# Will this change to a Trainium2 kernel pass its check?

The kernel runs 3 model parts in a row (pythia1b, helium, granmoe) on the 8 cores of one Trainium2 chip. It is written with Tile and Bass and kept as a source tree under src/, which a build step joins into one file. The check builds it, runs it in the instruction-level simulator with the race detector on, and compares the outputs with a reference. The source before the change passes.

## The change

~~~diff
--- a/src/common/rows.py
+++ b/src/common/rows.py
@@ -10,8 +10,8 @@
     there = evacuate.copy(k, nc.vector, bank, done, out, bank.b[0:Q, 0:2 * P * n].rearrange("p (t f) -> p t f", t=2))
     s.frees(done, *(own[j] for j in which))
     s.frees(there, rows)
-def send(k, dst, src):
-    k.x.send_home(dst[:, :, :, :], lambda r: [(dst[:, t, r], src[:, t, 0]) for t in range(2)])
+def send(k, dst, src, cols=slice(0, 256)):
+    k.x.send_home(dst[:, :, :, :], lambda r: [(dst[:, t, r, cols], src[:, t, 0, cols]) for t in range(2)])
 def store(k, engines, stores):
     for _ in k.x.at_home(*engines):
         for queue, rows, out in stores:
--- a/src/schedule.py
+++ b/src/schedule.py
@@ -19,7 +19,7 @@
     targets = [*k.py.recv[LATE], *k.py.recv[EARLY], *k.py.y, k.he.last_recv, k.he.recv, k.gr.recv, k.he.rows, k.py.rows[EARLY]]
     with tc.manual_schedule():
         k.nc.gpsimd.memset(k.gr.recv[:], 0.0)
-        k.x = Exchange(k, [t[:] for t in targets] + [k.py.late_rows[:, :, :, :]], 15)
+        k.x = Exchange(k, [t[:] for t in targets] + [k.py.late_rows[:, :, :, :]], 16)
         first_rows(k)
         attention_and_late_rows(k)
         late_exchange(k)
@@ -73,16 +73,17 @@
         fold.tile(k, s, LATE, 0)
     k.x.gather_tiles(p.y[0][:], p.own[LATE][0][:])
     with Section(k) as s:
+        up.tiles(k, s, EARLY, (3,))
         fold.tile(k, s, LATE, 1)
     k.x.gather_tiles(p.y[1][:], p.own[LATE][1][:])
     with Section(k) as s:
-        up.tiles(k, s, EARLY, (3, 4))
-        wait(k.nc.sync, k.mark["hid", EARLY, 4])
+        up.tiles(k, s, EARLY, (4, 5))
+        wait(k.nc.sync, k.mark["hid", EARLY, 5])
         k.stream.run(s, helium_load.gate_up(k, 1))
-        up.tiles(k, s, EARLY, (5, 6, 7))
+        up.tiles(k, s, EARLY, (6, 7))
         rows.turn(k, s, p.own[LATE], p.rows[LATE], (0, 1))
     with Section(k) as s:
-        down.tiles(k, s, EARLY, EVEN[:1])
+        down.tiles(k, s, EARLY, EVEN[:3])
         k.nc.scalar.preload_act_table(ACT.Sqrt)
 def helium(k):
     with Section(k) as s:
@@ -102,7 +103,7 @@
         k.stream.run(s, granmoe_load.projections(k))
         k.stream.run(s, granmoe_load.cache(k, "v"))
     with Section(k) as s:
-        down.tiles(k, s, EARLY, EVEN[1:2])
+        down.tiles(k, s, EARLY, EVEN[3:4])
         helium_down.tiles(k, s, range(8))
     k.x.send(k.he.last_recv[:], k.he.last[:], repeat="R p d t -> S p R d t")
     with Section(k) as s:
@@ -113,7 +114,7 @@
     p, he = k.py, k.he
     rows.send(k, p.late_rows, p.rows[LATE])
     with Section(k) as s:
-        down.tiles(k, s, EARLY, EVEN[2:])
+        down.tiles(k, s, EARLY, EVEN[4:])
     k.x.scatter_parts(p.recv[EARLY][0][:], p.part[EARLY][0][:])
     out = k.outs[0]
     rows.store(k, [ENG.SP], [(k.nc.sync, p.rows[LATE][:], out[192:384, 0:256]), (k.nc.sync, p.late_rows[:, :, 1:8], out[192:384, 256:])])
@@ -136,22 +137,24 @@
     k.x.scatter_parts(p.recv[EARLY][1][:], p.part[EARLY][1][:])
     with Section(k) as s:
         there = granmoe_scores.emit(k, s)
-        fold.tile(k, s, EARLY, 0)
-        warm.fill(k, s, 12)
+        folded = fold.tile(k, s, EARLY, 0)
+        warm.fill(k, s, 5)
+        rows.turn(k, s, p.own[EARLY], p.rows[EARLY], (0,), folded)
+        warm.fill(k, s, 3)
         there = granmoe_mix.turn(k, s, there)
         warm.fill(k, s, 5)
         there = granmoe_mix.values(k, s, there, new)
-        warm.fill(k, s, 5)
+    rows.send(k, p.rows[EARLY], p.rows[EARLY], slice(0, 128))
+    with Section(k) as s:
+        folded = fold.tile(k, s, EARLY, 1)
         output.project(k, s, there)
-        warm.fill(k, s, 8)
+        rows.turn(k, s, p.own[EARLY], p.rows[EARLY], (1,), folded)
     output.send(k)
+    rows.send(k, p.rows[EARLY], p.rows[EARLY], slice(128, 256))
 def ends(k):
     p = k.py
     with Section(k) as s:
-        there = fold.tile(k, s, EARLY, 1)
-        rows.turn(k, s, p.own[EARLY], p.rows[EARLY], (0, 1), there)
-    rows.send(k, p.rows[EARLY], p.rows[EARLY])
-    with Section(k) as s:
+        warm.fill(k, s, 16)
         output.finish(k, s)
     k.nc.scalar.dma_start(out=k.outs[2][:, :], in_=k.gr.rows[:])
     rows.store(k, [ENG.SP, ENG.Activation], [(k.nc.sync, k.he.rows[:], k.outs[1][:, :]), (k.nc.scalar, p.rows[EARLY][:], k.outs[0][0:192, :])])
~~~

## Review

The diff changes src/schedule.py around the EARLY sections, moves rows.turn and rows.send for p.rows[EARLY], and raises the count handed to Exchange from 15 to 16. Starting from that file: in what order do the sections, sends, scatters and waits stand before the change, and which names carry them?

~~~text
$ cat -n src/schedule.py | sed -n '1,80p'
1	from src.common import rows, setup, warm
2	from src.common.exchange import Exchange
3	from src.common.kernel import Kernel
4	from src.common.names import ACT, ENG
5	from src.common.order import Section, wait
6	from src.granmoe import keys, load as granmoe_load, mix as granmoe_mix, norm as granmoe_norm, output, project as granmoe_project
7	from src.granmoe import rotation, scores as granmoe_scores
8	from src.granmoe.plan import Plan as GranmoePlan
9	from src.helium import down as helium_down, fold as helium_fold, gate, load as helium_load, norm as helium_norm
10	from src.helium.plan import Plan as HeliumPlan
11	from src.pythia1b import down, fold, load, mix, norm, project, scores, tables, up
12	from src.pythia1b.config import EARLY, LATE
13	from src.pythia1b.plan import Plan as PythiaPlan
14	EVEN, ODD = range(0, 16, 2), range(1, 16, 2)
15	def run(tc, ins, outs):
16	    k = Kernel(tc, ins, outs)
17	    setup.place(k)
18	    k.py, k.he, k.gr = PythiaPlan(k), HeliumPlan(k), GranmoePlan(k)
19	    targets = [*k.py.recv[LATE], *k.py.recv[EARLY], *k.py.y, k.he.last_recv, k.he.recv, k.gr.recv, k.he.rows, k.py.rows[EARLY]]
20	    with tc.manual_schedule():
21	        k.nc.gpsimd.memset(k.gr.recv[:], 0.0)
22	        k.x = Exchange(k, [t[:] for t in targets] + [k.py.late_rows[:, :, :, :]], 15)
23	        first_rows(k)
24	        attention_and_late_rows(k)
25	        late_exchange(k)
26	        helium(k)
27	        granmoe(k)
28	        ends(k)
29	        k.x.close()
30	    k.arena.close()
31	def first_rows(k):
32	    weights = load.weights(k)
33	    setup.early(k)
34	    with Section(k) as s:
35	        load.rows(k, s)
36	        k.stream.batch(s, k.small[0], k.vectors[0].loads(), k.nc.scalar)
37	        small = k.vectors[1].loads() + load.angles(k) + granmoe_load.angles(k)
38	        k.stream.batch(s, k.small[1], small[:4], k.nc.sync)
39	        k.stream.run(s, weights[:4])
40	        k.stream.batch(s, k.small[1], small[4:], k.nc.sync)
41	        s.frees((k.small[1], k.small[1].n), *(t for t, _, _ in small))
42	        k.stream.run(s, weights[4:])
43	        k.nc.scalar.preload_act_table(ACT.Sqrt)
44	        norm.emit(k, s)
45	    load.residual(k)
46	    project.emit(k)
47	    rotation.emit(k)
48	def attention_and_late_rows(k):
49	    p = k.py
50	    with Section(k) as s:
51	        k.stream.run(s, helium_load.gate_up(k, 0))
52	        scores.emit(k, s)
53	        up.tiles(k, s, LATE, (0, 1, 2))
54	        mix.turn(k, s, LATE)
55	        up.tiles(k, s, LATE, (3,))
56	        mix.values(k, s, LATE)
57	        up.tiles(k, s, LATE, (4,))
58	        mix.turn(k, s, EARLY)
59	        up.tiles(k, s, LATE, (5,))
60	        mix.values(k, s, EARLY)
61	        up.tiles(k, s, LATE, (6, 7))
62	        s.frees(k.mark["scores"], p.q, p.k)
63	    with Section(k) as s:
64	        tables.residual(k, s)
65	    for j, which in enumerate((EVEN, ODD)):
66	        with Section(k) as s:
67	            down.tiles(k, s, LATE, which)
68	        k.x.scatter_parts(p.recv[LATE][j][:], p.part[LATE][j][:])
69	def late_exchange(k):
70	    p = k.py
71	    with Section(k) as s:
72	        up.tiles(k, s, EARLY, (0, 1, 2))
73	        fold.tile(k, s, LATE, 0)
74	    k.x.gather_tiles(p.y[0][:], p.own[LATE][0][:])
75	    with Section(k) as s:
76	        fold.tile(k, s, LATE, 1)
77	    k.x.gather_tiles(p.y[1][:], p.own[LATE][1][:])
78	    with Section(k) as s:
79	        up.tiles(k, s, EARLY, (3, 4))
80	        wait(k.nc.sync, k.mark["hid", EARLY, 4])
~~~

The order up to line 80 is printed: first_rows, attention_and_late_rows, late_exchange, helium, granmoe, ends, with Exchange built at line 22 with the count 15. The rest of the same file stands open: where do the old rows.turn, rows.send and rows.store of p.rows[EARLY] stand, and how many k.x exchanges follow line 80?

~~~text
$ cat -n src/schedule.py | sed -n '80,159p'
80	        wait(k.nc.sync, k.mark["hid", EARLY, 4])
81	        k.stream.run(s, helium_load.gate_up(k, 1))
82	        up.tiles(k, s, EARLY, (5, 6, 7))
83	        rows.turn(k, s, p.own[LATE], p.rows[LATE], (0, 1))
84	    with Section(k) as s:
85	        down.tiles(k, s, EARLY, EVEN[:1])
86	        k.nc.scalar.preload_act_table(ACT.Sqrt)
87	def helium(k):
88	    with Section(k) as s:
89	        gains = helium_norm.gains(k, s)
90	        total = helium_norm.squares(k, s)
91	        first = [gate.products(k, s, f, None if f else gains) for f in range(3)]
92	        root = helium_norm.root(k, s, total)
93	        for f, (bank, up) in enumerate(first):
94	            gate.finish(k, s, bank, f, up, root)
95	        gate.tiles(k, s, (3,), root)
96	    with Section(k) as s:
97	        gate.tiles(k, s, (4, 5, 6), root)
98	        keys.pad(k, s)
99	        k.stream.run(s, helium_load.down(k))
100	        k.stream.run(s, granmoe_load.output(k))
101	        k.stream.run(s, granmoe_load.cache(k, "k"))
102	        k.stream.run(s, granmoe_load.projections(k))
103	        k.stream.run(s, granmoe_load.cache(k, "v"))
104	    with Section(k) as s:
105	        down.tiles(k, s, EARLY, EVEN[1:2])
106	        helium_down.tiles(k, s, range(8))
107	    k.x.send(k.he.last_recv[:], k.he.last[:], repeat="R p d t -> S p R d t")
108	    with Section(k) as s:
109	        helium_down.tiles(k, s, range(8, 16))
110	        output.zeros(k, s)
111	    k.x.send(k.he.recv[:], k.he.part[:], rearrange="R p (S a) t -> S p R a t")
112	def granmoe(k):
113	    p, he = k.py, k.he
114	    rows.send(k, p.late_rows, p.rows[LATE])
115	    with Section(k) as s:
116	        down.tiles(k, s, EARLY, EVEN[2:])
117	    k.x.scatter_parts(p.recv[EARLY][0][:], p.part[EARLY][0][:])
118	    out = k.outs[0]
119	    rows.store(k, [ENG.SP], [(k.nc.sync, p.rows[LATE][:], out[192:384, 0:256]), (k.nc.sync, p.late_rows[:, :, 1:8], out[192:384, 256:])])
120	    with Section(k) as s:
121	        keys.pairs(k, s, range(12))
122	        down.tiles(k, s, EARLY, ODD[:2])
123	        folded = helium_fold.tiles(k, s)
124	        down.tiles(k, s, EARLY, ODD[2:5])
125	        h, squared = granmoe_norm.rows(k, s)
126	        down.tiles(k, s, EARLY, ODD[5:6])
127	        root = granmoe_norm.root(k, s, squared)
128	        there = granmoe_project.emit(k, s, h, root)
129	        rows.turn(k, s, he.own, he.rows, (0, 1), folded)
130	        down.tiles(k, s, EARLY, ODD[6:7])
131	    rows.send(k, he.rows, he.rows)
132	    with Section(k) as s:
133	        new, marks = granmoe_project.turn(k, s, there)
134	        down.tiles(k, s, EARLY, ODD[7:8])
135	        wait(k.nc.tensor, *marks)
136	    k.x.scatter_parts(p.recv[EARLY][1][:], p.part[EARLY][1][:])
137	    with Section(k) as s:
138	        there = granmoe_scores.emit(k, s)
139	        fold.tile(k, s, EARLY, 0)
140	        warm.fill(k, s, 12)
141	        there = granmoe_mix.turn(k, s, there)
142	        warm.fill(k, s, 5)
143	        there = granmoe_mix.values(k, s, there, new)
144	        warm.fill(k, s, 5)
145	        output.project(k, s, there)
146	        warm.fill(k, s, 8)
147	    output.send(k)
148	def ends(k):
149	    p = k.py
150	    with Section(k) as s:
151	        there = fold.tile(k, s, EARLY, 1)
152	        rows.turn(k, s, p.own[EARLY], p.rows[EARLY], (0, 1), there)
153	    rows.send(k, p.rows[EARLY], p.rows[EARLY])
154	    with Section(k) as s:
155	        output.finish(k, s)
156	    k.nc.scalar.dma_start(out=k.outs[2][:, :], in_=k.gr.rows[:])
157	    rows.store(k, [ENG.SP, ENG.Activation], [(k.nc.sync, k.he.rows[:], k.outs[1][:, :]), (k.nc.scalar, p.rows[EARLY][:], k.outs[0][0:192, :])])
~~~

Exchange is imported from src/common/exchange.py at line 2 of src/schedule.py and built with 15 at line 22. The change makes that 16 and adds one send. How does Exchange use the count, its semaphores and the waits of send_home, send, scatter_parts, gather_tiles and at_home?

~~~text
$ cat -n src/common/exchange.py | sed -n '1,75p'
1	from concourse.replica_groups import get_cc_xor_peer_info
2	from src.common.names import CORES, ENG
3	ALL = [list(range(CORES))]
4	ARMS = 128
5	class Exchange:
6	    def __init__(self, k, targets, slots):
7	        self.k = k
8	        self.guard = k.tc.collective(replica_groups=ALL, shared_outs=targets, sems=slots)
9	        self.cc = self.guard.__enter__()
10	        self.slot = 0
11	    def close(self):
12	        self.guard.__exit__(None, None, None)
13	    def send(self, dst, src, **pattern):
14	        sem = self.cc.sems[self.slot]
15	        self.slot += 1
16	        inc = self.cc.remote_dma_broadcast_einops(dst, src, remote_sem=sem, **pattern)
17	        self.cc.wait_inc(sem, inc, acquire=[dst])
18	    def scatter_parts(self, dst, src):
19	        self.send(dst, src, rearrange="R p S t -> S p R t")
20	    def gather_tiles(self, dst, src):
21	        self.send(dst, src, repeat="R p t -> S p R t")
22	    def send_home(self, whole, pairs):
23	        sem = self.cc.sems[self.slot]
24	        self.slot += 1
25	        for arm in self.k.tc.SwitchCoreId([ENG.Pool], n=ARMS):
26	            rank = arm.logical % CORES
27	            if rank:
28	                peer = get_cc_xor_peer_info(arm.logical, rank)
29	                for dst, src in pairs(rank):
30	                    self.cc.remote_dma(dst, src, remote_sem=sem, pid=peer.peer_pid, routing_id=peer.peer_routing_id, dma_engine_mask=peer.peer_dma_mask)
31	            else:
32	                masks = (get_cc_xor_peer_info(arm.logical + r, r).peer_dma_mask for r in range(1, CORES))
33	                self.cc.wait_inc(sem, len(pairs(1)) * sum(mask.bit_count() for mask in masks), acquire=[whole])
34	    def at_home(self, *engines):
35	        for arm in self.k.tc.SwitchCoreId(engines, n=ARMS):
36	            if arm.logical % CORES == 0:
37	                yield
~~~

Exchange takes one semaphore per send in call order; in send_home, lines 22 to 33, the wait_inc that acquires the whole tile stands in the arm of rank 0. Hazards: a sem index past the count, columns sent before their turn, and a second turn writing a tile already acquired. rows.send and rows.turn stand in src/common/rows.py of the diff: what columns do they write, and on which engine?

~~~text
$ cat -n src/common/rows.py | sed -n '1,25p'
1	from src.common import evacuate, transpose
2	from src.common.names import P
3	Q = 96
4	def turn(k, s, own, rows, which, *marks):
5	    nc, n = k.nc, len(which)
6	    bank = k.banks.next(s)
7	    pairs = [(bank.b[0:Q, P * (n * t + i):P * (n * t + i + 1)], own[j][:, Q * t:Q * (t + 1)]) for t in range(2) for i, j in enumerate(which)]
8	    done = transpose.into(k, bank, pairs, P, *marks)
9	    out = rows[:, :, 0, P * which[0]:P * (which[-1] + 1)]
10	    there = evacuate.copy(k, nc.vector, bank, done, out, bank.b[0:Q, 0:2 * P * n].rearrange("p (t f) -> p t f", t=2))
11	    s.frees(done, *(own[j] for j in which))
12	    s.frees(there, rows)
13	def send(k, dst, src):
14	    k.x.send_home(dst[:, :, :, :], lambda r: [(dst[:, t, r], src[:, t, 0]) for t in range(2)])
15	def store(k, engines, stores):
16	    for _ in k.x.at_home(*engines):
17	        for queue, rows, out in stores:
18	            queue.dma_start(out=out.rearrange("(t p) n -> p t n", p=Q), in_=rows.rearrange("p t r f -> p t (r f)"))
~~~

Lines 5 to 12 of rows.py show that turn writes columns P*first to P*(last+1) of slot 0 by nc.vector, then calls s.frees on own and rows. Section is imported from src/common/order.py at line 5 of src/schedule.py. What do Section, frees and wait there do to tiles at section end, and who waits for whom?

~~~text
$ cat -n src/common/order.py | sed -n '1,60p'
1	class Count:
2	    def __init__(self, tc, name):
3	        self.name, self.sem = name, tc.alloc_semaphore(name)
4	        self.n = 0
5	        self.entry = 0
6	        self.seen = {}
7	    def up(self, inst, after=None, by=1):
8	        if after is not None and after[1] > after[0].entry:
9	            inst.wait_op(after[0].sem, after[1] - after[0].entry, "sem-ge")
10	        inst.then_inc(self.sem, by)
11	        self.n += by
12	        return self, self.n
13	def wait(engine, *marks):
14	    for mark in marks:
15	        if mark is None:
16	            continue
17	        count, value = mark
18	        if value > count.entry and value > count.seen.get(engine, 0):
19	            engine.wait_ge(count.sem, value - count.entry)
20	            count.seen[engine] = value
21	class Section:
22	    def __init__(self, k):
23	        self.k, self.done, self.last, self.constants = k, {}, {}, {}
24	    def __enter__(self):
25	        for count in self.k.counts:
26	            count.entry = count.n
27	            count.seen = {}
28	        self.guard = self.k.tc.tile_critical(done=self.done)
29	        self.guard.__enter__()
30	        self.banks = {}
31	        self.k.section = self
32	        return self
33	    def frees(self, mark, *tensors):
34	        count, value = mark
35	        assert value > count.entry, "a mark from before this section"
36	        for t in tensors:
37	            before = self.last.get((t.name, count.name))
38	            self.last[t.name, count.name] = (count, max(value, before[1] if before else 0), t)
39	    def __exit__(self, *exc):
40	        if exc[0] is None:
41	            for bank in self.banks.values():
42	                if bank.free is not None and bank.free[1] > bank.free[0].entry:
43	                    self.frees(bank.free, bank.tensor)
44	            for count, value, t in self.last.values():
45	                self.done.setdefault((count.sem, value - count.entry), []).append(t[:])
46	            for count in self.k.counts:
47	                if count.n > count.entry:
48	                    self.done.setdefault((count.sem, count.n - count.entry), [])
49	            if self.done:
50	                self.done[next(iter(self.done))].extend(t[:] for t in self.constants.values())
51	            self.k.section = None
52	        return self.guard.__exit__(*exc)
~~~

Lines 13 to 20 of order.py skip a wait on a mark older than the section; lines 44 to 48 enter the section's own marks and freed tiles in done, the dict that line 28 hands to tile_critical. Tile placement is open: p.rows[EARLY], p.own, p.part and p.recv belong to PythiaPlan, imported from src/pythia1b/plan.py at line 13 of src/schedule.py. Where do these tiles lie and which share bytes?

~~~text
$ cat -n src/pythia1b/plan.py | sed -n '1,60p'
1	from src.common.names import BF, F32, P
2	from src.pythia1b.config import FF_TILES, HALF, K, Q, ROWS
3	class Plan:
4	    def __init__(self, k):
5	        a = k.arena.place
6	        self.w_k = a("early", 0, "w_k", [P, K, 256], BF, (0, 2))
7	        self.w_q = a("early", 8192, "w_q", [P, K, 256], BF, (0, 2))
8	        self.w_v = a("early", 16384, "w_v", [P, K, 256], BF, (0, 2))
9	        self.x = [a("early", 24576 + 4096 * i, f"x{i}", [P, 2048], BF, (0, 1)) for i in range(3)]
10	        self.xt = a("early", 36864, "xt", [P, K, ROWS], BF, (1, 2))
11	        self.ha = a("early", 49152, "ha", [P, K, ROWS], BF, (1, 2))
12	        self.hm = a("hm", 0, "hm", [P, K, ROWS], BF, (1, 6))
13	        self.w_o = a("mlp", 0, "w_o", [P, 2, 2048], BF, (0, 10))
14	        self.w_up = [a("mlp", 8192 * (1 + i), f"w_up{i}", [P, 4, 1024], BF, (0, 6)) for i in range(4)]
15	        self.w_down = [a("mlp", 8192 * (5 + i), f"w_down{i}", [P, 2, 2048], BF, (0, 10)) for i in range(4)]
16	        self.stats = a("att", 5376, "stats", [P, 3, 4, 6], F32, (1, 1))
17	        self.mv = a("att", 5664, "mv", [P, 3, 5], F32, (1, 1))
18	        self.soft = a("const", 1536, "soft", [Q, 4, 4], F32, (3, 4))
19	        self.bias = a("const", 1600, "bias_od", [P, 2], F32, (0, 11))
20	        self.xc = a("att", 2304, "xc", [P, 3, 256], BF, (1, 6))
21	        self.angles = [a("att", 1536 + 384 * i, f"angles{i}", [P, 3, 64], BF, (0, 1)) for i in range(2)]
22	        self.xct = a("att", 0, "xct", [P, 2, ROWS], BF, (0, 11))
23	        self.cos = a("att", 3840, "cos", [64, ROWS], BF, (0, 2))
24	        self.sin = a("att", 4608, "sin", [64, ROWS], BF, (0, 2))
25	        self.k = a("att", 5376, "k", [P, 2, ROWS], BF, (2, 4))
26	        self.q = a("att", 6912, "q", [P, 2, ROWS], BF, (2, 4))
27	        self.v = a("att", 8448, "v", [P, 3, 256], BF, (2, 4))
28	        self.turn = a("att", 9984, "turn", [64, 2, ROWS], F32, (2, 2))
29	        self.p = [a("att", 9984 + 768 * i, f"p{i}", [Q, ROWS], BF, (3, 4)) for i in range(4)]
30	        self.pt = [a("att", 3840, "pt_early", [P, 2, HALF], BF, (4, 4)), a("att", 13056, "pt_late", [P, 3, HALF], BF, (4, 4))]
31	        self.mix = [a("att", 1536, "mix_early", [P, 2, HALF], BF, (4, 10)), a("att", 4608, "mix_late", [P, 2, HALF], BF, (4, 5))]
32	        self.hid = [[a("hid", 3072 * (1 - h) + 384 * f, f"hid{h}{f}", [P, HALF], BF, (4, 5) if h else (6, 10)) for f in range(FF_TILES)] for h in range(2)]
33	        self.part = [[a("part", 3072 * j, f"part{h}{j}", [P, 8, HALF], BF, (5, 6) if h else (7, 11)) for j in range(2)] for h in range(2)]
34	        self.recv = [None, [a("late", 3072 * j, f"recv1{j}", [P, 8, HALF], BF, (0, 6)) for j in range(2)]]
35	        self.recv[0] = [a(*at, f"recv0{j}", [P, 8, HALF], BF, life) for j, (at, life) in enumerate(((("att", 2304), (7, 11)), (("early", 8192), (10, 11))))]
36	        self.y = [a("late", 6144 + 3072 * j, f"y{j}", [P, 8, HALF], BF, (0, 10)) for j in range(2)]
37	        self.own = [[a("small", 6144 + 768 * (1 - h) + 384 * j, f"own{h}{j}", [P, HALF], BF, (5, 11)) for j in range(2)] for h in range(2)]
38	        self.rows = [a("early", 49152, "rows0", [Q, 2, 8, 256], BF, (10, 11)), a("small", 8448, "rows1", [Q, 2, 1, 256], BF, (6, 11))]
39	        self.late_rows = k.nc.dram_tensor("late_rows", [Q, 2, 8, 256], BF)
~~~

plan.py line 38 puts rows0 at early 49152 with 8192 bytes from [Q, 2, 8, 256] BF, life (10, 11), and a send into it now stands ahead of output.project. From the place calls there: which tiles of the other plans in src lie in region early, small or att, over which offsets and lives?

~~~text
$ grep -rnE 'a\("(early|small)"|a\(\*at|"att", 2304|def place|sems\b|k\.x\.|rows\.send|"early": ' src
src/schedule.py:29:        k.x.close()
src/schedule.py:68:        k.x.scatter_parts(p.recv[LATE][j][:], p.part[LATE][j][:])
src/schedule.py:74:    k.x.gather_tiles(p.y[0][:], p.own[LATE][0][:])
src/schedule.py:77:    k.x.gather_tiles(p.y[1][:], p.own[LATE][1][:])
src/schedule.py:107:    k.x.send(k.he.last_recv[:], k.he.last[:], repeat="R p d t -> S p R d t")
src/schedule.py:111:    k.x.send(k.he.recv[:], k.he.part[:], rearrange="R p (S a) t -> S p R a t")
src/schedule.py:114:    rows.send(k, p.late_rows, p.rows[LATE])
src/schedule.py:117:    k.x.scatter_parts(p.recv[EARLY][0][:], p.part[EARLY][0][:])
src/schedule.py:131:    rows.send(k, he.rows, he.rows)
src/schedule.py:136:    k.x.scatter_parts(p.recv[EARLY][1][:], p.part[EARLY][1][:])
src/schedule.py:153:    rows.send(k, p.rows[EARLY], p.rows[EARLY])
src/common/arena.py:8:    "early": 61440,
src/common/arena.py:28:    def place(self, region, at, name, shape, dtype, phases):
src/common/setup.py:4:def place(k):
src/common/rows.py:14:    k.x.send_home(dst[:, :, :, :], lambda r: [(dst[:, t, r], src[:, t, 0]) for t in range(2)])
src/common/rows.py:16:    for _ in k.x.at_home(*engines):
src/common/exchange.py:8:        self.guard = k.tc.collective(replica_groups=ALL, shared_outs=targets, sems=slots)
src/common/exchange.py:14:        sem = self.cc.sems[self.slot]
src/common/exchange.py:23:        sem = self.cc.sems[self.slot]
src/pythia1b/plan.py:6:        self.w_k = a("early", 0, "w_k", [P, K, 256], BF, (0, 2))
src/pythia1b/plan.py:7:        self.w_q = a("early", 8192, "w_q", [P, K, 256], BF, (0, 2))
src/pythia1b/plan.py:8:        self.w_v = a("early", 16384, "w_v", [P, K, 256], BF, (0, 2))
src/pythia1b/plan.py:9:        self.x = [a("early", 24576 + 4096 * i, f"x{i}", [P, 2048], BF, (0, 1)) for i in range(3)]
src/pythia1b/plan.py:10:        self.xt = a("early", 36864, "xt", [P, K, ROWS], BF, (1, 2))
src/pythia1b/plan.py:11:        self.ha = a("early", 49152, "ha", [P, K, ROWS], BF, (1, 2))
src/pythia1b/plan.py:20:        self.xc = a("att", 2304, "xc", [P, 3, 256], BF, (1, 6))
src/pythia1b/plan.py:35:        self.recv[0] = [a(*at, f"recv0{j}", [P, 8, HALF], BF, life) for j, (at, life) in enumerate(((("att", 2304), (7, 11)), (("early", 8192), (10, 11))))]
src/pythia1b/plan.py:37:        self.own = [[a("small", 6144 + 768 * (1 - h) + 384 * j, f"own{h}{j}", [P, HALF], BF, (5, 11)) for j in range(2)] for h in range(2)]
src/pythia1b/plan.py:38:        self.rows = [a("early", 49152, "rows0", [Q, 2, 8, 256], BF, (10, 11)), a("small", 8448, "rows1", [Q, 2, 1, 256], BF, (6, 11))]
src/granmoe/output.py:21:    k.x.send_home(recv[:], lambda r: [(recv[:, r], recv[:, 0])])
src/granmoe/plan.py:15:        self.kt = a("early", 0, "g_kt", [P, PAIRS, KEYS], BF, (9, 10))
src/granmoe/plan.py:16:        self.y1 = a("early", 14336, "g_y1", [P, K, ROWS], BF, (10, 11))
src/granmoe/plan.py:17:        self.sq = a("early", 14720, "g_sq", [P, K, ROWS], BF, (10, 10))
src/granmoe/plan.py:18:        self.h = a("early", 15104, "g_h", [P, K, ROWS], BF, (10, 10))
src/granmoe/plan.py:19:        self.root = a("early", 15488, "g_root", [P, ROWS], F32, (10, 10))
src/granmoe/plan.py:20:        self.qkv = a("early", 15584, "g_qkv", [P, 2, ROWS], BF, (10, 10))
src/granmoe/plan.py:21:        self.qb = a("early", 15680, "g_qb", [P, PAIRS * 52], BF, (10, 10))
src/granmoe/plan.py:22:        self.vn = a("early", 16928, "g_vn", [ROWS, 64], BF, (10, 10))
src/granmoe/plan.py:23:        self.p = a("early", 17056, "g_p", [48, KEYS], BF, (10, 10))
src/granmoe/plan.py:24:        self.pt = a("early", 17728, "g_pt", [P, 3, 48], BF, (10, 10))
(58 lines in all)
~~~

The grep shows g_y1, g_sq, g_h, g_root, g_qkv, g_qb, g_vn, g_p and g_pt at early 14336 to 17728, below rows0 at 49152; eighteen of its 58 lines were cut, so overlap stays open. src/granmoe/output.py line 21 holds another send_home. What does output.project wait for, now that its mark there comes from the earlier section?

~~~text
$ cat -n src/granmoe/output.py | sed -n '1,50p'
1	from src.common import evacuate, fold, matmul, transpose
2	from src.common.names import ALU, P
3	from src.common.order import wait
4	from src.granmoe.config import K, RESIDUAL, ROWS
5	def zeros(k, s):
6	    nc, p = k.nc, k.gr
7	    k.mark["qb0"] = k.dve.up(nc.vector.memset(p.qb[:], 0.0))
8	    k.mark["mix0"] = k.dve.up(nc.vector.memset(p.mix[:], 0.0))
9	    s.frees(k.mark["qb0"], p.qb)
10	    s.frees(k.mark["mix0"], p.mix)
11	def project(k, s, there):
12	    nc, p = k.nc, k.gr
13	    bank = k.banks.next(s)
14	    for d in range(K):
15	        done = matmul.group(k, bank, bank.f[:, ROWS * d:ROWS * (d + 1)], [(p.w_o[:, g, P * d:P * (d + 1)], p.mix[:, g, :]) for g in range(2)], there)
16	    sent = evacuate.copy(k, nc.vector, bank, done, p.recv[:, 0], bank.f[:, 0:K * ROWS])
17	    s.frees(done, p.mix, p.w_o)
18	    s.frees(sent, p.recv)
19	def send(k):
20	    recv = k.gr.recv
21	    k.x.send_home(recv[:], lambda r: [(recv[:, r], recv[:, 0])])
22	def finish(k, s):
23	    nc, p = k.nc, k.gr
24	    bank = k.banks.next(s)
25	    done = fold.parts(k, bank, bank.f[:, 0:K * ROWS], [p.recv[:, r, :] for r in range(8)])
26	    wait(nc.vector, done)
27	    summed = bank.f[:, 0:K * ROWS].rearrange("p (c b) -> p c b", c=K)
28	    bank.free = there = k.dve.up(nc.vector.scalar_tensor_tensor(out=p.y2[:], in0=summed, scalar=RESIDUAL, in1=p.y1[:], op0=ALU.mult, op1=ALU.add))
29	    s.frees(done, p.recv)
30	    s.frees(there, p.y1, p.y2)
31	    bank = k.banks.next(s)
32	    turned = transpose.into(k, bank, [(bank.b[0:ROWS, P * c:P * (c + 1)], p.y2[:, c, :]) for c in range(K)], P, there)
33	    there = evacuate.copy(k, nc.vector, bank, turned, p.rows[:], bank.b[0:ROWS, :])
34	    s.frees(turned, p.y2)
35	    s.frees(there, p.rows)
~~~

output.py lines 13 to 18 pass the mark there to matmul.group over p.mix, so the order across sections rests on what frees p.mix and on the section entry. Exchange lines 8, 16, 30 and 33 call collective, remote_dma_broadcast_einops, remote_dma and wait_inc. Where in lib/concourse are these, with shared_outs and the sems limit?

~~~text
$ grep -rnE 'def (remote_dma|wait_inc|collective|remote_dma_broadcast_einops|tile_critical)\b|shared_outs|remote_sem_count|acquire=|class .*Collective' lib/concourse
(library or docs, not printed)
~~~

The grep pointed to bass.py 811, integration.py 7088 and uses of acquire in several lib kernels; the definition of wait_inc for the tile collective was cut or absent. The section split between values and output.project decides more: does src/granmoe/mix.py, imported in src/schedule.py, free p.mix under the mark that writes it?

~~~text
$ cat -n src/granmoe/mix.py | sed -n '1,60p'
1	from src.common import evacuate, transpose
2	from src.common.names import P
3	from src.common.order import wait
4	from src.granmoe.config import PAIRS, ROWS
5	TILES = [(0, 128), (1, 128), (2, 65)]
6	def turn(k, s, there):
7	    nc, p = k.nc, k.gr
8	    bank = k.banks.next(s)
9	    pairs = [(bank.b[0:n, 48 * j:48 * j + 48], p.p[:, P * j:P * j + n]) for j, n in TILES]
10	    done = transpose.into(k, bank, pairs, 48, there)
11	    evacuate.copy(k, nc.vector, bank, done, p.pt[:, 0:2, :], bank.b[:, 0:96])
12	    there = evacuate.copy(k, nc.vector, bank, done, p.pt[0:65, 2, :], bank.b[0:65, 96:144])
13	    s.frees(done, p.p)
14	    s.frees(there, p.pt)
15	    return there
16	def values(k, s, there, new):
17	    nc, p = k.nc, k.gr
18	    bank = k.banks.next(s)
19	    wait(nc.tensor, bank.free, there, new)
20	    for i in range(PAIRS):
21	        for j, n in TILES:
22	            v = p.v[j][0:n, 2 * i:2 * i + 2, :].rearrange("p b e -> p (b e)")
23	            inst = nc.tensor.matmul(bank.f[:, 4 * i:4 * i + 4], lhsT=v, rhs=p.pt[0:n, j, 4 * i:4 * i + 4], start=j == 0, stop=j == 2)
24	    done = k.pe.up(inst)
25	    wait(nc.vector, done, k.mark["mix0"])
26	    for d in range(2):
27	        r = slice(64 * d, 64 * d + 64)
28	        src = bank.f[r, 0:48].rearrange("p (i d g) -> p g i d", d=2, g=2)[:, :, :, d]
29	        there = k.dve.up(nc.vector.tensor_copy(out=p.mix[r].rearrange("p g (i d) -> p g i d", d=2)[:, :, :, d], in_=src))
30	    bank.free = there
31	    s.frees(done, p.pt, *p.v)
32	    s.frees(there, p.mix)
33	    return there
~~~

mix.py line 32 frees p.mix under the mark of line 29, so order.py line 45 carries p.mix into the next section. Open is rows0: the whole tile is acquired at the first send, then turned and sent again. For the Tile collective that exchange.py lines 8, 16, 30 and 33 call, which lib lines define acquire?

~~~text
$ grep -rnE '^class TileCollectiveContext|^ +def (remote_dma|wait_inc|collective)\(|[Aa]cquire.*(twice|again|once|own|remote|peer|order)|sems (must|at most|exceed)|len\(sems\)|MAX_.*SEM' lib/concourse
(library or docs, not printed)
~~~

The printed lines of the grep gave no cap that 16 semaphores would break, and no definition of acquire. The earlier grep pointed to collective in integration.py line 7088. Do the lines there say what shared_outs and acquire require when a shared tile is written locally between two sends?

~~~text
$ cat -n lib/concourse/kernels/custom_comms/integration.py | sed -n '7088,7167p'
(library or docs, not printed)
~~~

The lines of integration.py describe another collective and do not say what acquire or shared_outs require for a local write between two sends, so that point stays open and weighs against the answer. The offsets, columns, frees and the order of the sends were read. Does the check bear out the answer passes?

## Verdict

1. The change splits the turn and send of p.rows[EARLY] into columns 0:128 and 128:256, moves output.project into a second section, shifts up and down tiles, and raises the count to 16. 2. Before, one section turned both halves and one send followed. 3. Semaphores: exchange.py lines 14 and 23 take a new index per send, so the two sends share no semaphore. Printed lines of schedule.py and output.py make twelve old sends, with one more now; the grep was cut, but the count also rises by one. 4. Columns: rows.py line 9 turns exactly the half that each send takes. Line 12 frees rows under the vector mark, and order.py line 45 puts it in done before the send. 5. output.project with an older mark: order.py line 18 skips the wait, but mix.py line 32 frees p.mix, likely enough for the section entry. 6. Memory: rows0 lies at early 49152, life (10, 11). The granmoe tiles printed lie lower; cut lines leave the rest open. In the order of the text both sends come after the scatter of line 136. 7. The risk that weighs most is the second turn writing a tile already acquired whole and read by the first send. Slot 0 columns 128:256 touch neither the bytes read by send one nor the peers' slots 1 to 7. The library rule for this was not read, so it stays open. 8. Deadlock: in exchange.py lines 25 to 33 the wait_inc stands in the home core's arm, and the peers' arms hold sends and no wait_inc.

Forecast: passes.

## The check

~~~text
tile_stack_pythia1b_helium_granmoe.py: 49 modules, 1349 lines
Relative error of output 0 in the simulator: 4.121e-03
Relative error of output 1 in the simulator: 4.896e-03
Relative error of output 2 in the simulator: 4.998e-03
1 passed
~~~

## What the pass rests on

The check passed, with output 0 at a relative error of 4.121e-03. In schedule.py of the diff both turns now follow their fold inside one section and take folded as the mark, and fold is imported from src/pythia1b at line 11. Which mark does fold.tile return, and what does it free?

~~~text
$ cat -n src/pythia1b/fold.py | sed -n '1,40p'
1	from src.common import evacuate, fold
2	from src.pythia1b.config import HALF, columns
3	def tile(k, s, half, j):
4	    p = k.py
5	    bank = k.banks.next(s)
6	    recv, out = p.recv[half][j], p.own[half][j]
7	    done = fold.parts(k, bank, bank.f[:, 0:HALF], [recv[:, r, :] for r in range(8)])
8	    there = evacuate.add_tensor(k, bank, done, out[:], bank.f[:, 0:HALF], p.xct[:, j, columns(half)], p.bias[:, j:j + 1])
9	    s.frees(done, recv)
10	    s.frees(there, out, p.bias, p.xct)
11	    return there
~~~

fold.py shows that evacuate.add_tensor writes own and gives the returned mark there; the printed lines did not name its engine. rows.py line 8 passes the mark to transpose.into, from src/common/transpose.py. Does transpose.into wait on its marks on the tensor engine, and what else does it wait for before the transposes read own?

~~~text
$ cat -n src/common/transpose.py | sed -n '1,30p'
1	from src.common.order import wait
2	def into(k, bank, pairs, rows, *marks):
3	    nc = k.nc
4	    wait(nc.tensor, bank.free, *marks)
5	    for out, in_ in pairs:
6	        inst = nc.tensor.transpose(out, in_, k.use(k.ident)[0:rows, 0:rows])
7	    return k.pe.up(inst)
~~~

fold.py line 8 calls evacuate.add_tensor, and both rows.turn and fold.tile take their evacuation from src/common/evacuate.py by the import lines. Which engine runs add_tensor, which count carries its mark, and which marks do the evacuations set on the bank that a later bank.next or wait may reuse?

~~~text
$ cat -n src/common/evacuate.py | sed -n '1,40p'
1	from src.common.names import ACT, ALU
2	from src.common.order import wait
3	def copy(k, engine, bank, ready, out, in_):
4	    wait(engine, ready)
5	    if engine is k.nc.scalar:
6	        bank.free = k.act.up(engine.copy(out=out, in_=in_))
7	    else:
8	        bank.free = k.dve.up(engine.tensor_copy(out=out, in_=in_))
9	    return bank.free
10	def add_column(k, engine, bank, ready, out, in_, column):
11	    wait(engine, ready)
12	    if engine is k.nc.scalar:
13	        bank.free = k.act.up(engine.activation(out=out, in_=in_, func=ACT.Identity, bias=column, scale=1.0))
14	    else:
15	        bank.free = k.dve.up(engine.tensor_scalar_add(out, in_, column))
16	    return bank.free
17	def add_tensor(k, bank, ready, out, in_, other, column=None):
18	    nc = k.nc
19	    wait(nc.vector, ready)
20	    if column is None:
21	        inst = nc.vector.tensor_tensor(out=out, in0=in_, in1=other, op=ALU.add)
22	    else:
23	        inst = nc.vector.scalar_tensor_tensor(out=out, in0=in_, scalar=column, in1=other, op0=ALU.add, op1=ALU.add)
24	    bank.free = k.dve.up(inst)
25	    return bank.free
26	def add_then_scale(k, bank, ready, out, in_, column, factor):
27	    wait(k.nc.vector, ready)
28	    bank.free = k.dve.up(k.nc.vector.tensor_scalar(out=out, in0=in_, scalar1=column, scalar2=factor, op0=ALU.add, op1=ALU.mult))
29	    return bank.free
~~~

transpose.py line 4 waits on nc.tensor for bank.free and the given marks; evacuate.py lines 19 to 24 write own on nc.vector under k.dve, the mark that fold.tile returns. The change now puts fold, output.project and the turn of tile 1 in one section. Does the check fail when the turn no longer takes that mark?

The mark folded guards p.own[EARLY][1]: nc.vector writes it in evacuate.add_tensor, and nc.tensor reads it in transpose.into within the same section, where a wait comes from the marks handed over. Line 4 of transpose.py then waits for bank.free alone, which need not cover the fold. The matmuls of output.project between them take time but likely give no order from nc.vector to nc.tensor. Without the mark the transposes should read own01 unordered with its write, as a data race.

~~~diff
--- a/src/schedule.py
+++ b/src/schedule.py
@@ -148,7 +148,7 @@
     with Section(k) as s:
         folded = fold.tile(k, s, EARLY, 1)
         output.project(k, s, there)
-        rows.turn(k, s, p.own[EARLY], p.rows[EARLY], (1,), folded)
+        rows.turn(k, s, p.own[EARLY], p.rows[EARLY], (1,))
     output.send(k)
     rows.send(k, p.rows[EARLY], p.rows[EARLY], slice(128, 256))
 def ends(k):
~~~

The check should fail with a RaceCondition from the race detector on own01, between the vector write of the fold and the tensor engine's transpose; an uninitialized read of own01 is the less likely form.

~~~text
tile_stack_pythia1b_helium_granmoe.py: 49 modules, 1349 lines
E   concourse.bass_interp.WorkerRaceCondition: Worker process crashed during simulation: 2 (exit code 1), 3 (exit code 1), 4 (exit code 1), 5 (exit code 1), 6 (exit code 1), 7 (exit code 1), 8 (exit code 1)
E   Worker 2 raised bass_rust.RaceCondition: Single-core race (core 1)
E   READ(timed_kernel/own01_170) without proper synchronization with prior op WRITE(timed_kernel/own01_170) which is DVE instruction #205, but this READ is only synchronized with DVE instructions through #204.
E   Prior Instruction I-3396 : DVE TensorScalarPtr wait:S[act]>=90 out=[dt.bfloat16@timed_kernel/own01_170_set:[[192, 128], [1, 192]]] in=[dt.float32@bank7_set:[[512, 128], [1, 192]], dt.float32@timed_kernel/bias_od_124_set+1:[[2, 128], [1, 1]], dt.bfloat16@timed_kernel/xct_128_set+384:[[768, 128], [1, 192]]] op0=AluOpType.add reverse0=False op1=AluOpType.add reverse1=False apply_transpose=False is_tensor_scalar_addr=False is_scalar_tensor_tensor=True is_tensor_tensor_scan=False negate_second_output=False  update:S[dve]++1 layer=timed_kernel
E   Current Instruction I-3415 :  PE Matmult out=[dt.bfloat16@bank1_set:[[1024, 96], [1, 128]]] in=[dt.bfloat16@timed_kernel/ident_94_set:[[128, 128], [1, 128]], dt.bfloat16@timed_kernel/own01_170_set:[[192, 128], [1, 96]]] start_tensor_calc=True stop_tensor_calc=True is_transpose=True tile_size=(128, 128) tile_position=(0, 0)  layer=timed_kernel
E   Prior WRITE AP: PhysicalAccessPattern(ap=[[192, 128], [1, 192]], offset=0, dtype=dt.bfloat16, dynamic_ap_info=None, memref='timed_kernel/own01_170', memsetref='timed_kernel/own01_170_set', shape_register=None, bass_ap=None)
E   Current READ AP: PhysicalAccessPattern(ap=[[192, 128], [1, 96]], offset=0, dtype=dt.bfloat16, dynamic_ap_info=None, memref='timed_kernel/own01_170', memsetref='timed_kernel/own01_170_set', shape_register=None, bass_ap=None)
E   Shadow view of prior WRITE:1656
E   Shadow view of current READ:1657
E   Prior Instruction Traceback:
E     File "test_sim_stack_pythia1b_helium_granmoe.py", line 1161, in test_tile_stack_pythia1b_helium_granmoe
E       _rtest()
E     File "test_sim_stack_pythia1b_helium_granmoe.py", line 867, in test_tile_stack_pythia1b_helium_granmoe
E       _ret = tile_stack_pythia1b_helium_granmoe_kernel(tc, ins, outs)
E     File "src/main.py:15, in tile_stack_pythia1b_helium_granmoe_kernel
E       schedule__run(tc, ins, outs)
E     File "src/schedule.py:27, in schedule__run
E       schedule__granmoe(k)
E     File "src/schedule.py:149, in schedule__granmoe
E       folded = pythia1b_fold__tile(k, s, pythia1b_config__EARLY, 1)
E     File "src/pythia1b/fold.py:8, in pythia1b_fold__tile
E       there = common_evacuate__add_tensor(k, bank, done, out[:], bank.f[:, 0:pythia1b_config__HALF], p.xct[:, j, pythia1b_config__columns(half)], p.bias[:, j:j + 1])
E     File "src/common/evacuate.py:23, in common_evacuate__add_tensor
E       inst = nc.vector.scalar_tensor_tensor(out=out, in0=in_, scalar=column, in1=other, op0=common_names__ALU.add, op1=common_names__ALU.add)
E   Current Instruction Traceback:
E     File "test_sim_stack_pythia1b_helium_granmoe.py", line 1161, in test_tile_stack_pythia1b_helium_granmoe
E       _rtest()
E     File "test_sim_stack_pythia1b_helium_granmoe.py", line 867, in test_tile_stack_pythia1b_helium_granmoe
E       _ret = tile_stack_pythia1b_helium_granmoe_kernel(tc, ins, outs)
E     File "src/main.py:15, in tile_stack_pythia1b_helium_granmoe_kernel
E       schedule__run(tc, ins, outs)
E     File "src/schedule.py:27, in schedule__run
E       schedule__granmoe(k)
E     File "src/schedule.py:151, in schedule__granmoe
E       common_rows__turn(k, s, p.own[pythia1b_config__EARLY], p.rows[pythia1b_config__EARLY], (1,))
E     File "src/common/rows.py:8, in common_rows__turn
E       done = common_transpose__into(k, bank, pairs, common_names__P, *marks)
E     File "src/common/transpose.py:6, in common_transpose__into
E       inst = nc.tensor.transpose(out, in_, k.use(k.ident)[0:rows, 0:rows])
E   caused by RuntimeError: in instruction I-3415: OpDebugInfo(OpDebugInfoData { op_name: None, tensorizer_id: None, filename: Some("tile_stack_pythia1b_helium_granmoe.py"), lineno: Some(225), bass_funcname: Some("common_transpose__into"), kernel_name: Some("test_tile_stack_pythia1b_helium_granmoe:timed_kernel"), 
E   (The other workers' errors are in this exception's `raised`, and on stderr.)
1 failed
~~~

## Why

In the changed src/schedule.py, fold.tile writes p.own[EARLY][1] (own01) on the vector engine, and rows.turn transposes it on the tensor engine in the same section. The mark folded passes through src/common/rows.py to line 4 of src/common/transpose.py, where the tensor engine waits on the dve count; the source before the change handed that mark over too (lines 151 and 152). The changed kernel passed; with folded taken from the turn of tile 1, worker 2 reported a RaceCondition: the transpose read own01 synchronized through DVE instruction 204, while the fold's write was 205. The runs do not isolate the separate sends, the count of 16 or the turn of tile 0. With fold and turn of own01 in one section, the versions that handed over the fold's mark passed, and the one without it raced.

Read before the verdict: src/schedule.py:1-80, src/schedule.py:80-159, src/common/exchange.py:1-75, src/common/rows.py:1-25, src/common/order.py:1-60, src/pythia1b/plan.py:1-60, src/granmoe/output.py:1-50, src/granmoe/mix.py:1-60, lib/concourse/kernels/custom_comms/integration.py:7088-7167.
